# Will this change to a Trainium2 kernel pass its check?

The kernel runs 3 model parts in a row (loftr, wavlm, wan) on the 8 cores of one Trainium2 chip. It is written with Tile and Bass and kept as a source tree under src/, which a build step joins into one file. The check builds it, runs it in the instruction-level simulator with the race detector on, and compares the outputs with a reference. The source before the change passes.

## The change

~~~diff
--- a/src/common/stream.py
+++ b/src/common/stream.py
@@ -24,10 +24,10 @@
         lane.up(engine.dma_start(out=dst, in_=src), 16)
         lane.holds(holds, at=lane.n)
         return lane, lane.n
-    def halves(self, key, dst, w, parts=2):
+    def halves(self, key, dst, w, parts=2, only=None):
         src = weight_view(w)
         kt = src.shape[1]
-        for i in range(parts):
+        for i in range(parts) if only is None else [only]:
             rows = slice(i * kt // parts, (i + 1) * kt // parts)
             self.at[(*key, i)] = self.load(dst[:, rows, :], src[:, rows, :], dst)
 def weight_view(w):
--- a/src/loftr/front.py
+++ b/src/loftr/front.py
@@ -26,9 +26,9 @@
     s.small.up(nc.scalar.dma_start(out=t["l_bv"][0:1, :], in_=ins["loftr_b_v"].unsqueeze(0)), 16)
     s.small.holds(t["l_bias"], t["l_bv"], t["l_vrows"])
     s.rows.holds(t["l_vrows"])
-def later_loads(s, t, ins, names):
+def later_loads(s, t, ins, names, only=None):
     for name in names:
-        s.halves(("l", name), t["l_w" + name.lstrip("m")], ins["loftr_w_" + name])
+        s.halves(("l", name), t["l_w" + name.lstrip("m")], ins["loftr_w_" + name], only=only)
 def tokens_in(h, s, k, t):
     nc, pe, dve = h.nc, h.pe, h.dve
     bank = h.bank[0]
--- a/src/schedule.py
+++ b/src/schedule.py
@@ -43,13 +43,15 @@
     x.scatter((l["l_got"][:, :], l["l_send"][:, :]), pattern=ROWS)
     with s.block(h, "stream_loftr_o", gate=l["l_got"]):
         loftr_front.later_loads(s, l, ins, ("o",))
+        loftr_front.later_loads(s, l, ins, ("mup",), only=0)
     loftr.queries(h, k, l)
     loftr.prefix(h, k, l)
     x.scatter((l["l_pab"][:, :], l["l_pre"][:, :]), pattern=ROWS)
     loftr.inside(h, k, l)
     wan.mem_columns(h, k, n)
     with s.block(h, "stream_wavlm", gate=l["l_pab"], small=[s.late, s.bias]):
-        loftr_front.later_loads(s, l, ins, ("mup", "mdown"))
+        loftr_front.later_loads(s, l, ins, ("mup",), only=1)
+        loftr_front.later_loads(s, l, ins, ("mdown",))
         wavlm_loads.bias_loads(s.bias, nc.sync, w, ins)
         wavlm_loads.loads(s, w, ins, ("k", "v", "q"))
         wavlm_loads.small_loads(h, s.late, nc.sync, k, w, ins)
@@ -58,12 +60,14 @@
     loftr.feed_forward(h, k, l)
     with s.block(h, "stream_wavlm_o"):
         wavlm_loads.loads(s, w, ins, ("o",))
+        wan_loads.slot_columns(h, s, n, ins)
     wavlm.project(h, s, k, w, l["l_y"], l["l_y"][:, :, 0:NA])
     window(x, w)
     loftr.rows_out(h, k, l)
     wan.keep_warm(h, k, 10)
+    wavlm.attention(h, k, w)
     wavlm.vector_table(h, k, w)
-    wavlm.attention(h, k, w, l["l_y"], l["l_y"][:, :, 0:NA])
+    wavlm.close_attention(h, k, w, l["l_y"], l["l_y"][:, :, 0:NA])
     with s.block(h, "stream_mod", gate=w["w_vn"], small=[s.late]):
         wan_loads.late_small(h, s.late, nc.sync, n, ins)
         wan_loads.mod_columns(s, n, ins, 0)
@@ -74,9 +78,8 @@
     wan.modulation(h, k, n)
     x.gather((n["n_modg"][:, :].rearrange("p (r c) -> p r c", r=8), n["n_msend"][:, :]), stream="mod")
     y0.send(x, l["l_ynat"], w["w_xg1"][:, :, :, :])
-    with s.block(h, "stream_slots", gate=w["w_xg1"]):
-        wan_loads.slot_columns(h, s, n, ins)
-        wan_loads.square(s, n, ins, "cq", range(0, 1))
+    with s.block(h, "stream_cq0", gate=w["w_xg1"]):
+        wan_loads.square(s, n, ins, "cq", range(0, 2))
     wavlm.feed_forward(h, k, w)
     x.scatter(*((flat(w[f"w_parts{c}"]), flat(w[f"w_part{c}"])) for c in range(2)))
     wan.rope_tables(h, k, n)
@@ -84,14 +87,14 @@
     wan.fold(h, n, range(0, 3))
     wan.keep_warm(h, k, 8)
     with s.block(h, "stream_cq2", gate=w["w_parts1"]):
-        wan_loads.square(s, n, ins, "cq", range(1, 2))
+        wan_loads.square(s, n, ins, "cq", range(2, 4))
     wavlm.finish(h, k, w)
     wan.input_norm(h, k, n, w)
     x.gather((flat(n["n_ng"]), flat3(n["n_wn"])))
     wan.fold(h, n, range(3, 6))
     wan.keep_warm(h, k, 12)
-    with s.block(h, "stream_cq3", gate=n["n_ng"]):
-        wan_loads.square(s, n, ins, "cq", range(2, 4))
+    with s.block(h, "stream_o", gate=n["n_ng"]):
+        wan_loads.square(s, n, ins, "o", range(0, 3))
     wan.queries_keys(h, k, n)
     x.gather((n["n_sg"][:, :], n["n_srow"][:, :]), pattern="R p f -> S (R p) f")
     x.after(n["n_sg"][:, :])
@@ -101,7 +104,8 @@
     wan.keep_warm(h, k, 6, bank=5)
     x.settle("quiet")
     with s.block(h, "stream_co", gate=n["n_sg"]):
-        wan_loads.square(s, n, ins, "o", range(0, 4))
+        wan_loads.square(s, n, ins, "o", range(3, 4))
+        wan_loads.square(s, n, ins, "co", range(0, 3))
     wan.self_attention(h, k, n)
     x.scatter((flat(n["n_recv"]), flat(n["n_send"])))
     wan.normal_keys(h, k, n)
@@ -110,7 +114,7 @@
     wan.zeros(h, n)
     wavlm.rows_out(h, k, w)
     with s.block(h, "stream_last", gate=n["n_recv"]):
-        wan_loads.square(s, n, ins, "co", range(0, 4))
+        wan_loads.square(s, n, ins, "co", range(3, 4))
     wan.token_stages(h, k, n, w)
     with s.block(h, "stream_ffn"):
         wan_loads.feed_forward(s, n, ins)
--- a/src/wavlm/close.py
+++ b/src/wavlm/close.py
@@ -15,8 +15,6 @@
     nc, pe, act, dve = h.nc, h.pe, h.act, h.dve
     bank = h.bank[2]
     matmul.bias_cols(nc, bank[:, 0:384], t["w_bias"][:, 3, :], k["pick64"], 6, N)
-    pe.wait(act, act.n)
-    pe.wait(dve, dve.n)
     done = pe.up(matmul.weight_cols(nc, bank, t["w_wo"], t["w_mixT"], range(KT), 6, N))
     dve.wait(pe, done)
     x1 = dve.up(nc.vector.tensor_tensor(t["w_x1"][:, :, :], bank[:, 0:384].rearrange("p (k n) -> p k n", n=N), x, ALU.add))
--- a/src/wavlm/layer.py
+++ b/src/wavlm/layer.py
@@ -21,16 +21,20 @@
         h.nc.gpsimd.memset(k["rows2"][:, :], 0.0)
         h.pool.up(h.nc.gpsimd.memset(t["w_qbd"][:, :, :, :], 0.0))
         h.pool.holds(t["w_qbd"], k["rows2"])
-def attention(h, k, t, src, view):
+def attention(h, k, t):
     with h.section("wavlm_attend"):
-        used = [*h.bank[0:5], *h.bank[6:8]]
         attend.window_attention(h, k, t)
+        h.pe.holds(*_names(t, "kg", "qbd", "pos", "p", "vn", "pT"), k["ident"], k["flip"], *h.bank[0:5])
+        h.act.holds(*_names(t, "p", "pT", "neg", "sum", "mixT"), *h.bank[0:5])
+        h.dve.holds(*_names(t, "p", "pT", "neg", "sum", "mixT"), *h.bank[0:5])
+def close_attention(h, k, t, src, view):
+    with h.section("wavlm_close"):
+        used = [h.bank[2], *h.bank[6:8]]
         close.project(h, k, t, view)
         h.table(GELU)
-        h.pe.holds(*_names(t, "kg", "qbd", "pos", "p", "vn", "pT", "mixT", "wo", "bias", "x1b", "sq"), *used)
-        h.pe.holds(*(k[n] for n in ("ident", "flip", "pick64", "ones")))
-        h.act.holds(*_names(t, "p", "pT", "neg", "sum", "mixT", "x1", "x1b", "c", "sq", "rs", "n"), k["vecs2"], *used)
-        h.dve.holds(*_names(t, "p", "pT", "neg", "sum", "mixT", "x1", "c", "rs", "n"), src, k["vecs2"], *used)
+        h.pe.holds(*_names(t, "mixT", "wo", "bias", "x1b", "sq"), k["pick64"], k["ones"], k["ident"], *used)
+        h.act.holds(*_names(t, "x1", "x1b", "c", "sq", "rs", "n"), k["vecs2"], *used)
+        h.dve.holds(*_names(t, "x1", "c", "rs", "n"), src, k["vecs2"], *used)
 def feed_forward(h, k, t):
     with h.section("wavlm_ffn"):
         bias = k["vecs2"][:, B_UP : B_UP + FF_TILES]
~~~

## Review

The diff moves weight loads between stream blocks in src/schedule.py and splits wavlm.attention from close_attention. This look starts at the hunks themselves: which gates, tiles and exchanges stand around each moved load before the change, and in what order are the blocks issued?

~~~text
$ cat -n src/schedule.py | sed -n '22,101p'
22	def run(tc, ins, outs):
23	    nc = tc.nc
24	    arena = Arena(nc)
25	    h = Hands(tc)
26	    s = Stream(tc)
27	    x = Exchange(tc)
28	    s.small, s.rows, s.late, s.bias = (Lane(tc, None, n) for n in ("small", "rows", "late", "bias"))
29	    k = arena.plan(consts.ROWS)
30	    l, w, n = arena.plan(loftr_plan.ROWS), arena.plan(wavlm_plan.ROWS), arena.plan(wan_plan.ROWS)
31	    ins = {name: v[:] for name, v in ins.items()}
32	    ins["table"] = nc.inline_tensor(consts.table_data(), name="table_in")[:, :]
33	    ins["percore"] = nc.inline_tensor(consts.per_core_data().reshape(8 * 128, consts.PER_CORE), name="percore_in")[:, :]
34	    y0, y1 = Rows(nc, "y0_all", NA + NB, BF16), Rows(nc, "y1_all", NA, BF16)
35	    loftr.opening(h, s, k, l, ins)
36	    with s.block(h, "stream_loftr", small=[s.late, s.bias]):
37	        wan_loads.mem_rows(s, n, ins)
38	        wan_loads.cross_columns(s, n, ins)
39	        wan_loads.bias_rows(s.late, nc.sync, n, ins)
40	        for rows in (y0, y1):
41	            rows.clear(s.bias, nc.sync, k["zero"])
42	    wavlm.zeros(h, k, w)
43	    x.scatter((l["l_got"][:, :], l["l_send"][:, :]), pattern=ROWS)
44	    with s.block(h, "stream_loftr_o", gate=l["l_got"]):
45	        loftr_front.later_loads(s, l, ins, ("o",))
46	    loftr.queries(h, k, l)
47	    loftr.prefix(h, k, l)
48	    x.scatter((l["l_pab"][:, :], l["l_pre"][:, :]), pattern=ROWS)
49	    loftr.inside(h, k, l)
50	    wan.mem_columns(h, k, n)
51	    with s.block(h, "stream_wavlm", gate=l["l_pab"], small=[s.late, s.bias]):
52	        loftr_front.later_loads(s, l, ins, ("mup", "mdown"))
53	        wavlm_loads.bias_loads(s.bias, nc.sync, w, ins)
54	        wavlm_loads.loads(s, w, ins, ("k", "v", "q"))
55	        wavlm_loads.small_loads(h, s.late, nc.sync, k, w, ins)
56	        wan_loads.vector_rows(h, s.late, nc.sync, k["rows2"], ins)
57	    loftr.closing(h, k, l, n)
58	    loftr.feed_forward(h, k, l)
59	    with s.block(h, "stream_wavlm_o"):
60	        wavlm_loads.loads(s, w, ins, ("o",))
61	    wavlm.project(h, s, k, w, l["l_y"], l["l_y"][:, :, 0:NA])
62	    window(x, w)
63	    loftr.rows_out(h, k, l)
64	    wan.keep_warm(h, k, 10)
65	    wavlm.vector_table(h, k, w)
66	    wavlm.attention(h, k, w, l["l_y"], l["l_y"][:, :, 0:NA])
67	    with s.block(h, "stream_mod", gate=w["w_vn"], small=[s.late]):
68	        wan_loads.late_small(h, s.late, nc.sync, n, ins)
69	        wan_loads.mod_columns(s, n, ins, 0)
70	        wan_loads.mod_columns(s, n, ins, 1)
71	        wavlm_loads.ffn_loads(s, w, ins)
72	    x.gather(*((flat(w[f"w_xg{c}"]), flat3(w[f"w_nb{c}"])) for c in range(2)))
73	    wan.cond(h, k, n)
74	    wan.modulation(h, k, n)
75	    x.gather((n["n_modg"][:, :].rearrange("p (r c) -> p r c", r=8), n["n_msend"][:, :]), stream="mod")
76	    y0.send(x, l["l_ynat"], w["w_xg1"][:, :, :, :])
77	    with s.block(h, "stream_slots", gate=w["w_xg1"]):
78	        wan_loads.slot_columns(h, s, n, ins)
79	        wan_loads.square(s, n, ins, "cq", range(0, 1))
80	    wavlm.feed_forward(h, k, w)
81	    x.scatter(*((flat(w[f"w_parts{c}"]), flat(w[f"w_part{c}"])) for c in range(2)))
82	    wan.rope_tables(h, k, n)
83	    wan.spread(h, k, n)
84	    wan.fold(h, n, range(0, 3))
85	    wan.keep_warm(h, k, 8)
86	    with s.block(h, "stream_cq2", gate=w["w_parts1"]):
87	        wan_loads.square(s, n, ins, "cq", range(1, 2))
88	    wavlm.finish(h, k, w)
89	    wan.input_norm(h, k, n, w)
90	    x.gather((flat(n["n_ng"]), flat3(n["n_wn"])))
91	    wan.fold(h, n, range(3, 6))
92	    wan.keep_warm(h, k, 12)
93	    with s.block(h, "stream_cq3", gate=n["n_ng"]):
94	        wan_loads.square(s, n, ins, "cq", range(2, 4))
95	    wan.queries_keys(h, k, n)
96	    x.gather((n["n_sg"][:, :], n["n_srow"][:, :]), pattern="R p f -> S (R p) f")
97	    x.after(n["n_sg"][:, :])
98	    x.gather((n["n_kv2g"][:, :, :, :, :].rearrange("p t a r c -> p (t a) r c"), flat(n["n_kvs2"], "p t a c -> p (t a) c")),
99	             pattern="R p j c -> S p j R c", stream="quiet")
100	    wan.values_rope(h, k, n)
101	    wan.keep_warm(h, k, 6, bank=5)
~~~

Lines 43-101 show stream blocks with a gate tile, except stream_wavlm_o at line 59, and lines 29-30 place the k, l, w and n tiles by arena.plan from ROWS lists. Hazards opened: bytes of slot, cq, o, co or mup tiles shared with live tiles; lane counts; PE, Activation and Vector order in the split attention. Where are these lists and the Arena, and who defines square, slot_columns and vector_table?

~~~text
$ grep -rnE '^ROWS|wan_plan|wavlm_plan|loftr_plan|class Arena|class Stream|class Lane|class Hands|def (square|slot_columns|vector_table|holds|wait|block|later_loads|window_attention|keep_warm|project|loads|window|section|table)\b|n_c?w?(cq|co|slot)|n_sq' src
src/wan/tokens.py:47:    pe.holds(*(t[f"n_wcq{q}"] for q in range(4)), at=done[1])
src/wan/tokens.py:51:        sq = act.up(nc.scalar.activation(t["n_sq"][:, 6 * b : 6 * b + 6, :], tiles(bank), ACT.Square))
src/wan/tokens.py:55:            ins = nc.tensor.matmul(total, lhsT=k["ones"][:, :], rhs=t["n_sq"][:, kk, :], start=kk == 0, stop=kk == KT - 1)
src/wan/tokens.py:110:        banks=(h.bank[6], h.bank[7]), c=t["n_c"][:, :, :], sq=t["n_sq"][:, :, :], rs=t["n_rs"][:, :],
src/wan/config.py:9:ROWS_USED = 87
src/wan/layer.py:9:    with h.section("wan_cond"):
src/wan/layer.py:18:def keep_warm(h, k, count, bank=7):
src/wan/crosskv.py:21:def project(h, k, t, banks):
src/wan/plan.py:2:ROWS = [
src/wan/plan.py:5:    *((f"n_wcq{q}", [128, 3, 1536], BF16, "W1", 36864 + 9216 * q) for q in range(4)),
src/wan/plan.py:6:    *((f"n_wco{q}", [128, 3, 1536], BF16, "W2", 9216 * q) for q in range(4)),
src/wan/plan.py:40:    ("n_sqr", [128, 2, 512], BF16, "AC", 7168),
src/wan/plan.py:64:    ("n_sq", [128, 12, 64], BF16, "AC", 13824),
src/wan/loads.py:12:    up(rows[COND : COND + 12, :], ins["wan_cond"].rearrange("o (n p) -> (o n) p", p=128))
src/wan/loads.py:33:def slot_columns(h, s, t, ins):
src/wan/loads.py:38:def square(s, t, ins, name, parts):
src/wan/qkv.py:6:def project(h, k, t):
src/wan/qkv.py:14:        sq = t["n_sqr"][:, order.index(slot) % 2, 0 : WIDTH[slot]]
src/wan/qkv.py:39:        squares[slot] = act.up(nc.scalar.activation(t["n_sqr"][:, i % 2, 0:n], out, ACT.Square, bias=t["n_bslot"][:, slot : slot + 1]))
src/wavlm/layer.py:8:def project(h, s, k, t, src, view):
src/wavlm/layer.py:14:def vector_table(h, k, t):
src/wavlm/close.py:14:def project(h, k, t, x):
src/wavlm/plan.py:2:ROWS = [
src/wavlm/exchange.py:1:def window(x, t):
src/wavlm/attend.py:5:def window_attention(h, k, t):
src/wavlm/qkv.py:6:def loads(s, t, ins, names):
src/wavlm/qkv.py:30:def project(h, s, k, t, x):
src/schedule.py:9:from src.loftr import plan as loftr_plan
src/schedule.py:13:from src.wan import plan as wan_plan
src/schedule.py:15:from src.wavlm import plan as wavlm_plan
src/schedule.py:30:    l, w, n = arena.plan(loftr_plan.ROWS), arena.plan(wavlm_plan.ROWS), arena.plan(wan_plan.ROWS)
src/common/arena.py:11:class Arena:
src/common/stream.py:4:class Stream:
src/common/stream.py:11:    def block(self, h, name, gate=None, small=()):
src/common/lanes.py:3:class Lane:
src/common/lanes.py:13:    def wait(self, lane, count):
src/common/lanes.py:16:    def holds(self, *tensors, at=None):
src/common/lanes.py:18:class Hands:
src/common/lanes.py:34:    def table(self, name):
src/common/lanes.py:37:    def section(self, name, extra=()):
(47 lines in all)
~~~

The grep showed n_wcq in W1 and n_wco in W2 at src/wan/plan.py lines 5-6, while Arena stands in src/common/arena.py and Stream in src/common/stream.py. This look opens that plan: which regions and offsets hold the slot, cq, o and co tiles, and which named tiles lie beside them?

~~~text
$ cat -n src/wan/plan.py | sed -n '1,80p'
1	from src.common.arena import BF16, F32
2	ROWS = [
3	    ("n_wmod", [128, 12, 1152], BF16, "W1", 36864),
4	    *((f"n_wo{q}", [128, 3, 1536], BF16, "W1", 9216 * q) for q in range(4)),
5	    *((f"n_wcq{q}", [128, 3, 1536], BF16, "W1", 36864 + 9216 * q) for q in range(4)),
6	    *((f"n_wco{q}", [128, 3, 1536], BF16, "W2", 9216 * q) for q in range(4)),
7	    ("n_wup", [128, 12, 560], BF16, "W1", 0),
8	    ("n_wdown", [112, 5, 1536], BF16, "W1", 13440),
9	    *((f"n_hg{c}", [128, 8, 3, 64], BF16, "W1", 36864 + 3072 * c) for c in range(4)),
10	    *((f"n_part{c}", [128, 8, 3, 64], BF16, "W1", 49152 + 3072 * c) for c in range(4)),
11	    *((f"n_parts{c}", [128, 8, 3, 64], BF16, "W1", 61440 + 3072 * c) for c in range(4)),
12	    ("n_raw", [128, 12, 3, 256], BF16, "W1", 0),
13	    ("n_wckv", [128, 12, 384], BF16, "WM", 18432),
14	    ("n_wf", [128, 6, 6, 128], BF16, "WF", 0),
15	    ("n_mem", [128, 2, 1536], BF16, "W2", 36864),
16	    ("n_memT", [128, 12, 256], BF16, "W2", 27648),
17	    ("n_junk", [128, 1536], BF16, "AC", 33472),
18	    ("n_junk32", [128, 2, 3, 128], F32, "W2", 30720),
19	    ("n_kvs2", [128, 2, 2, 192], BF16, "W1", 18432),
20	    ("n_kv2g", [128, 2, 2, 8, 192], BF16, "WM", 0),
21	    ("n_k2T", [128, 12, 256], BF16, "WM", 12288),
22	    ("n_modg", [128, 72], F32, "CK", 15456),
23	    ("n_mods", [128, 72], F32, "CK", 15744),
24	    ("n_sc", [128, 12], BF16, "CK", 16032),
25	    ("n_mod0", [128, 12], BF16, "CK", 16064),
26	    ("n_bslot", [128, 8], F32, "CK", 16096),
27	    ("n_btmp", [128, 6], F32, "CK", 16320),
28	    ("n_msend", [128, 9], F32, "CK", 16160),
29	    ("n_gg", [128, 12], F32, "CK", 16224),
30	    ("n_r2", [128, 2], F32, "CK", 16288),
31	    ("n_bias", [12, 4, 128], BF16, "CK", 7264),
32	    ("n_bckv", [1, 384], BF16, "CK", 5152),
33	    ("n_wn", [128, 6, 64], BF16, "AC", 29888),
34	    ("n_ng", [128, 8, 6, 64], BF16, "W2", 18432),
35	    ("n_csn", [128, 12, 64], BF16, "W1", 64512),
36	    ("n_dup", [128, 12, 128], BF16, "W2", 24576),
37	    ("n_cs", [128, 2, 768], BF16, "WM", 24576),
38	    ("n_kq", [128, 1792], BF16, "AC", 0),
39	    ("n_rot", [128, 1792], BF16, "AC", 3584),
40	    ("n_sqr", [128, 2, 512], BF16, "AC", 7168),
41	    ("n_t1", [128, 2, 512], BF16, "AC", 9216),
42	    ("n_t2", [128, 2, 512], BF16, "AC", 33472),
43	    ("n_rk", [128, 512], F32, "AC", 11264),
44	    ("n_p", [128, 3, 512], BF16, "AC", 13312),
45	    ("n_v", [128, 4, 256], BF16, "AC", 16384),
46	    ("n_pT", [128, 4, 768], BF16, "WM", 18432),
47	    ("n_srow", [1, 1024], BF16, "AC", 25280),
48	    ("n_sg", [8, 1024], BF16, "AC", 31424),
49	    ("n_neg", [128, 6], F32, "AC", 23296),
50	    ("n_tot", [128, 6], F32, "AC", 23328),
51	    ("n_rq", [128, 6], F32, "AC", 23360),
52	    ("n_send", [128, 8, 2, 64], BF16, "AC", 18432),
53	    ("n_recv", [128, 8, 2, 64], BF16, "AC", 20480),
54	    ("n_mixB", [128, 4, 64], BF16, "AC", 22784),
55	    ("n_x2", [128, 12, 64], F32, "W2", 36864),
56	    ("n_x2b", [128, 12, 64], BF16, "W2", 39936),
57	    ("n_x3", [128, 12, 64], F32, "W2", 41472),
58	    ("n_x3b", [128, 12, 64], BF16, "W2", 44544),
59	    ("n_q2p", [128, 6, 4, 64], BF16, "AC", 0),
60	    ("n_p2", [128, 6, 256], BF16, "AC", 3072),
61	    ("n_pT2", [128, 12, 128], BF16, "AC", 6144),
62	    ("n_cmix", [128, 12, 64], BF16, "AC", 9216),
63	    ("n_c", [128, 12, 64], F32, "AC", 10752),
64	    ("n_sq", [128, 12, 64], BF16, "AC", 13824),
65	    ("n_n", [128, 12, 64], BF16, "AC", 15360),
66	    *((f"n_h3{c}", [128, 3, 64], BF16, "AC", 16896 + 384 * c) for c in range(4)),
67	    ("n_rs", [128, 64], F32, "AC", 22528),
68	    ("n_hid", [112, 5, 512], BF16, "WM", 18432),
69	    ("n_y", [128, 12, 64], BF16, "AC", 0),
70	    ("n_ynat0", [64, 768], BF16, "AC", 3072),
71	    ("n_ynat1", [64, 768], BF16, "AC", 4608),
72	    ("n_yall0", [64, 8, 768], BF16, "WM", 0),
73	    ("n_yall1", [64, 8, 768], BF16, "AC", 6144),
74	]
~~~

The plan above shows the regions and offsets of the wan weight tiles. This look follows the region names W1 and W2 from src/wan/plan.py lines 5-6: which tiles anywhere in src/ carry a W region, and at what offsets?

~~~text
$ grep -rnE '"W[0-9A-Z]*"' src
src/wan/plan.py:3:    ("n_wmod", [128, 12, 1152], BF16, "W1", 36864),
src/wan/plan.py:4:    *((f"n_wo{q}", [128, 3, 1536], BF16, "W1", 9216 * q) for q in range(4)),
src/wan/plan.py:5:    *((f"n_wcq{q}", [128, 3, 1536], BF16, "W1", 36864 + 9216 * q) for q in range(4)),
src/wan/plan.py:6:    *((f"n_wco{q}", [128, 3, 1536], BF16, "W2", 9216 * q) for q in range(4)),
src/wan/plan.py:7:    ("n_wup", [128, 12, 560], BF16, "W1", 0),
src/wan/plan.py:8:    ("n_wdown", [112, 5, 1536], BF16, "W1", 13440),
src/wan/plan.py:9:    *((f"n_hg{c}", [128, 8, 3, 64], BF16, "W1", 36864 + 3072 * c) for c in range(4)),
src/wan/plan.py:10:    *((f"n_part{c}", [128, 8, 3, 64], BF16, "W1", 49152 + 3072 * c) for c in range(4)),
src/wan/plan.py:11:    *((f"n_parts{c}", [128, 8, 3, 64], BF16, "W1", 61440 + 3072 * c) for c in range(4)),
src/wan/plan.py:12:    ("n_raw", [128, 12, 3, 256], BF16, "W1", 0),
src/wan/plan.py:13:    ("n_wckv", [128, 12, 384], BF16, "WM", 18432),
src/wan/plan.py:14:    ("n_wf", [128, 6, 6, 128], BF16, "WF", 0),
src/wan/plan.py:15:    ("n_mem", [128, 2, 1536], BF16, "W2", 36864),
src/wan/plan.py:16:    ("n_memT", [128, 12, 256], BF16, "W2", 27648),
src/wan/plan.py:18:    ("n_junk32", [128, 2, 3, 128], F32, "W2", 30720),
src/wan/plan.py:19:    ("n_kvs2", [128, 2, 2, 192], BF16, "W1", 18432),
src/wan/plan.py:20:    ("n_kv2g", [128, 2, 2, 8, 192], BF16, "WM", 0),
src/wan/plan.py:21:    ("n_k2T", [128, 12, 256], BF16, "WM", 12288),
src/wan/plan.py:34:    ("n_ng", [128, 8, 6, 64], BF16, "W2", 18432),
src/wan/plan.py:35:    ("n_csn", [128, 12, 64], BF16, "W1", 64512),
src/wan/plan.py:36:    ("n_dup", [128, 12, 128], BF16, "W2", 24576),
src/wan/plan.py:37:    ("n_cs", [128, 2, 768], BF16, "WM", 24576),
src/wan/plan.py:46:    ("n_pT", [128, 4, 768], BF16, "WM", 18432),
src/wan/plan.py:55:    ("n_x2", [128, 12, 64], F32, "W2", 36864),
src/wan/plan.py:56:    ("n_x2b", [128, 12, 64], BF16, "W2", 39936),
src/wan/plan.py:57:    ("n_x3", [128, 12, 64], F32, "W2", 41472),
src/wan/plan.py:58:    ("n_x3b", [128, 12, 64], BF16, "W2", 44544),
src/wan/plan.py:68:    ("n_hid", [112, 5, 512], BF16, "WM", 18432),
src/wan/plan.py:72:    ("n_yall0", [64, 8, 768], BF16, "WM", 0),
src/wavlm/plan.py:3:    ("w_wk", [128, 6, 768], BF16, "W2", 0),
src/wavlm/plan.py:4:    ("w_wv", [128, 6, 768], BF16, "W2", 9216),
src/wavlm/plan.py:5:    ("w_wq", [128, 6, 768], BF16, "W2", 18432),
src/wavlm/plan.py:6:    ("w_wo", [128, 6, 768], BF16, "W2", 27648),
src/wavlm/plan.py:7:    ("w_wup", [128, 6, 384], BF16, "W2", 36864),
src/wavlm/plan.py:8:    ("w_wdown", [128, 3, 768], BF16, "W2", 41472),
src/wavlm/plan.py:13:    ("w_pos", [128, 6, 256], BF16, "WF", 0),
src/wavlm/plan.py:14:    ("w_qbd", [128, 6, 2, 64], BF16, "WF", 3072),
src/wavlm/plan.py:15:    ("w_vn", [128, 2, 768], BF16, "WF", 4608),
src/wavlm/plan.py:30:    *((f"w_xg{c}", [128, 8, 3, 64], BF16, "W2", 3072 * c) for c in range(2)),
src/wavlm/plan.py:31:    *((f"w_part{c}", [128, 8, 3, 64], BF16, "W2", 6144 + 3072 * c) for c in range(2)),
(52 lines in all)
~~~

The plan places n_kvs2 at W1 18432 inside n_wo2, n_csn at W1 64512 where n_wcq3 begins, n_raw at W1 0, and n_ng and n_dup in W2 beneath n_wco2. The region list was cut at 40 lines. Following those names: where are these tiles written, read and held?

~~~text
$ grep -rnE 'n_kvs2|n_csn|n_raw|n_dup|n_wo\b|n_wo\{|n_wcq\{|n_wco\{|n_ng"|n_kv2g|n_memT|n_junk32' src
src/wan/tokens.py:34:    pe.holds(*(t[f"n_wo{q}"] for q in range(4)), t["n_recv"], at=done[1])
src/wan/tokens.py:47:    pe.holds(*(t[f"n_wcq{q}"] for q in range(4)), at=done[1])
src/wan/tokens.py:84:                v = t["n_kv2g"][:, rt, 1, :, :].rearrange("p r c -> p (r c)")
src/wan/layer.py:26:        h.act.holds(t["n_memT"], h.bank[1])
src/wan/layer.py:27:        h.dve.holds(t["n_memT"], h.bank[0], h.bank[2])
src/wan/layer.py:36:        h.pe.holds(t["n_kv2g"], k["ident"], *h.bank[0:3])
src/wan/layer.py:52:        h.pe.holds(t["n_dup"], k["ident"], *h.bank[4:6])
src/wan/crosskv.py:19:        have = lane.up(copy(t["n_memT"][:, b * 4 : b * 4 + 4, :], view.rearrange("p (k r) -> p k r", r=256)))
src/wan/crosskv.py:28:            ins = nc.tensor.matmul(out, lhsT=t["n_memT"][:, kk, tt * 128 : tt * 128 + 128], rhs=t["n_wckv"][:, kk, :], start=False, stop=kk == 11)
src/wan/crosskv.py:36:        lane.holds(t["n_kvs2"], at=lane.up(copy(t["n_kvs2"][:, tt, :, :], bank[:, 0:384].rearrange("p (a c) -> p a c", a=2))))
src/wan/crosskv.py:38:    return t["n_kv2g"][:, tt, 0, :, :].rearrange("p r c -> p (r c)")
src/wan/rope.py:6:    out = t["n_dup"][:, :, :].rearrange("p a (i u) -> p a i u", u=2)
src/wan/rope.py:7:    dup = dve.up(nc.vector.tensor_copy(out, t["n_csn"][:, :, :].unsqueeze(3).to_broadcast([128, 12, 64, 2])))
src/wan/rope.py:12:            ins = nc.tensor.transpose(view[:, i * 128 : i * 128 + 128], t["n_dup"][:, b * 6 + i, :], k["ident"][:, :])
src/wan/plan.py:4:    *((f"n_wo{q}", [128, 3, 1536], BF16, "W1", 9216 * q) for q in range(4)),
src/wan/plan.py:5:    *((f"n_wcq{q}", [128, 3, 1536], BF16, "W1", 36864 + 9216 * q) for q in range(4)),
src/wan/plan.py:6:    *((f"n_wco{q}", [128, 3, 1536], BF16, "W2", 9216 * q) for q in range(4)),
src/wan/plan.py:12:    ("n_raw", [128, 12, 3, 256], BF16, "W1", 0),
src/wan/plan.py:16:    ("n_memT", [128, 12, 256], BF16, "W2", 27648),
src/wan/plan.py:18:    ("n_junk32", [128, 2, 3, 128], F32, "W2", 30720),
src/wan/plan.py:19:    ("n_kvs2", [128, 2, 2, 192], BF16, "W1", 18432),
src/wan/plan.py:20:    ("n_kv2g", [128, 2, 2, 8, 192], BF16, "WM", 0),
src/wan/plan.py:34:    ("n_ng", [128, 8, 6, 64], BF16, "W2", 18432),
src/wan/plan.py:35:    ("n_csn", [128, 12, 64], BF16, "W1", 64512),
src/wan/plan.py:36:    ("n_dup", [128, 12, 128], BF16, "W2", 24576),
src/wan/mod.py:36:                bank[:, i : i + 1], lhsT=t["n_raw"][:, kk, i // 2, (i % 2) * 128 : (i % 2) * 128 + 128],
src/wan/mod.py:59:            low = t["n_raw"][:, 6 + kk, :, bass.ds(at[0], 128)]
src/wan/mod.py:60:            top = t["n_raw"][:, kk, :, bass.ds(at[1], 128)]
src/wan/mod.py:61:            tmp = t["n_junk32"][:, slot, :, :]
src/wan/loads.py:37:        s.load(t["n_raw"][:, :, i, :], weight_view(ins["wan_" + name])[:, :, bass.ds(first * 128, 256)], t["n_raw"])
src/wan/loads.py:55:        lane.up(engine.dma_start(out=t["n_csn"][:, i * 6 : i * 6 + 4, :], in_=src), 16)
src/wan/loads.py:56:        lane.up(engine.dma_start(out=t["n_csn"][:, i * 6 + 4 : i * 6 + 6, :], in_=src[:, bass.ds(half * 2, 2), :]), 16)
src/wan/loads.py:57:    lane.holds(t["n_bias"], t["n_csn"])
src/wan/qkv.py:8:    ng, wf = t["n_ng"], t["n_wf"]
src/wan/qkv.py:60:                    out, lhsT=t["n_ng"][:, r, kk, :], rhs=t["n_wf"][:, kk, VA : VA + 2, :], start=kk == 0, stop=kk == 5,
src/schedule.py:90:    x.gather((flat(n["n_ng"]), flat3(n["n_wn"])))
src/schedule.py:93:    with s.block(h, "stream_cq3", gate=n["n_ng"]):
src/schedule.py:98:    x.gather((n["n_kv2g"][:, :, :, :, :].rearrange("p t a r c -> p (t a) r c"), flat(n["n_kvs2"], "p t a c -> p (t a) c")),
src/loftr/layer.py:69:        h.pe.holds(*_names(t, "mix", "mixT", "x1b", "sq", "wo", "bias"), n["n_memT"], n["n_wckv"], n["n_bckv"], *h.bank[1:6])
~~~

The tile plan was shown to overlap n_wo2 with n_kvs2 and n_wcq3 with n_csn by offsets. This look opens src/common/arena.py, named by the earlier grep: does the arena let two live tiles share bytes?

~~~text
$ cat -n src/common/arena.py | sed -n '1,60p'
1	from concourse import mybir
2	BF16, F32 = mybir.dt.bfloat16, mybir.dt.float32
3	SIZES = dict(W1=73728, W2=46080, WM=27648, WF=9216, CK=16384, AC=38912)
4	def region_starts():
5	    at, out = 0, {}
6	    for name, size in SIZES.items():
7	        out[name] = at
8	        at += size
9	    return out, at
10	STARTS, TOTAL = region_starts()
11	class Arena:
12	    def __init__(self, nc):
13	        self.nc = nc
14	        self.base = -(-nc.sbuf_base // 32) * 32
15	        self.fence = nc.alloc_sbuf_tensor("arena", [128, TOTAL], mybir.dt.uint8, align_bytes=32)
16	        self.placed = {}
17	    def place(self, name, shape, dtype, region, offset=0):
18	        size = mybir.dt.size(dtype)
19	        for n in shape[1:]:
20	            size *= n
21	        assert offset % 32 == 0 and offset + size <= SIZES[region], (name, offset, size, region)
22	        t = self.nc.alloc_sbuf_tensor_at(name, list(shape), dtype, offset=self.base + STARTS[region] + offset)
23	        self.placed[name] = t
24	        return t
25	    def plan(self, rows):
26	        return {name: self.place(name, shape, dtype, region, offset) for name, shape, dtype, region, offset in rows}
~~~

The classes Lane and Hands start at lines 3 and 18 of src/common/lanes.py, as the grep showed. This look opens that file for the holds calls which the diff splits and moves: what does holds do to a tile, and what do up and wait put on the engine?

~~~text
$ cat -n src/common/lanes.py | sed -n '1,70p'
1	from contextlib import contextmanager
2	LN_EXP, GELU = "natural_log_exp_and_others", "gelu_apprx_tanh_and_others"
3	class Lane:
4	    def __init__(self, tc, engine, name):
5	        self.e, self.sem, self.n, self.held = engine, tc.alloc_semaphore(name), 0, []
6	    def up(self, ins, by=1):
7	        ins.then_inc(self.sem, by)
8	        self.n += by
9	        return self.n
10	    def then(self, ins):
11	        self.wait(self, self.up(ins))
12	        return self.n
13	    def wait(self, lane, count):
14	        if count:
15	            self.e.wait_ge(lane.sem, count)
16	    def holds(self, *tensors, at=None):
17	        self.held.append((at, [t[:] for t in tensors]))
18	class Hands:
19	    def __init__(self, tc):
20	        self.tc, self.nc = tc, tc.nc
21	        nc = tc.nc
22	        self.pe, self.act, self.dve, self.pool = (
23	            Lane(tc, e, n) for e, n in ((nc.tensor, "pe"), (nc.scalar, "act"), (nc.vector, "dve"), (nc.gpsimd, "pool"))
24	        )
25	        self.sp = Lane(tc, nc.sync, "sp")
26	        self.lanes = [self.pe, self.act, self.dve, self.pool, self.sp]
27	        self._me = {}
28	        self.bank = [nc.alloc_psum_tensor(f"bank{i}", [128, 512]) for i in range(8)]
29	    def me(self, engine):
30	        key = str(engine.engine)
31	        if key not in self._me:
32	            self._me[key] = engine.partition_id()
33	        return self._me[key]
34	    def table(self, name):
35	        self.nc.scalar.preload_act_table_set(name)
36	    @contextmanager
37	    def section(self, name, extra=()):
38	        done = {}
39	        lanes = [*self.lanes, *extra]
40	        for lane in lanes:
41	            lane.n, lane.held = 0, []
42	        with self.tc.tile_critical(name=name, done=done):
43	            yield
44	            for lane in lanes:
45	                assert lane.n or not lane.held, f"{name}: {lane.sem} holds tensors but never counts"
46	                if lane.n:
47	                    done[(lane.sem, lane.n)] = []
48	                for at, tensors in lane.held:
49	                    done.setdefault((lane.sem, at or lane.n), []).extend(tensors)
~~~

The arena places tiles by fixed offset with no liveness, and holds lists tensors in the done map of the critical section. The n_kvs2 source at src/schedule.py line 98 and n_wo2 now loaded at the cq3 block share W1 18432. Following s.block: what do all its lines do with tiles and gates?

~~~text
$ grep -rnE . src/common/stream.py
1:from contextlib import contextmanager
2:from src.common.lanes import Lane
3:RING = 12
4:class Stream:
5:    def __init__(self, tc):
6:        self.tc = tc
7:        self.ring = [Lane(tc, tc.nc.sync, f"ring{i}") for i in range(RING)]
8:        self.turn = 0
9:        self.at = {}
10:    @contextmanager
11:    def block(self, h, name, gate=None, small=()):
12:        with h.section(name, [*self.ring, *small]):
13:            if gate is not None:
14:                sp = self.tc.nc.sync
15:                h.sp.up(sp.keepalive_nop([sp.lower_ap(gate[:])]))
16:                h.sp.holds(gate)
17:            yield
18:    def load(self, dst, src, holds, engine=None):
19:        lane = self.ring[self.turn % RING]
20:        self.turn += 1
21:        engine = engine or self.tc.nc.sync
22:        if lane.n:
23:            engine.wait_ge(lane.sem, lane.n)
24:        lane.up(engine.dma_start(out=dst, in_=src), 16)
25:        lane.holds(holds, at=lane.n)
26:        return lane, lane.n
27:    def halves(self, key, dst, w, parts=2):
28:        src = weight_view(w)
29:        kt = src.shape[1]
30:        for i in range(parts):
31:            rows = slice(i * kt // parts, (i + 1) * kt // parts)
32:            self.at[(*key, i)] = self.load(dst[:, rows, :], src[:, rows, :], dst)
33:def weight_view(w):
34:    return w.rearrange("(k p) n -> p k n", p=128)
~~~

Lines 11-26 of src/common/stream.py showed that a gate is held by one keepalive nop on SP and each load holds its tile at a ring count. The exchange code was not in that file. From x.gather and square in src/schedule.py: where do their definitions stand, who calls crosskv.project, and where is Stream.at read?

~~~text
$ grep -rnE 'class Exchange|def (gather|scatter|settle|after|_\w+|square|closing|attention)\(|crosskv\.project|s\.at\b|n_w"? ?\+|f"n_w?\{name\}|tile_critical|collective|tc\.[a-z_]+\(' src
src/wan/tokens.py:10:    return lambda k: t[f"n_w{name}{k // 3}"][:, k % 3, :]
src/wan/layer.py:6:def _names(t, *ns):
src/wan/crosskv.py:37:def _rows(t, tt):
src/wan/loads.py:38:def square(s, t, ins, name, parts):
src/wan/loads.py:41:        s.load(t[f"n_w{name}{q}"][:, :, :], src[:, 3 * q : 3 * q + 3, :], t[f"n_w{name}{q}"])
src/wan/selfatt.py:25:def attention(h, k, t, keys, rq):
src/wavlm/layer.py:6:def _names(t, *names):
src/wavlm/layer.py:24:def attention(h, k, t, src, view):
src/wavlm/close.py:7:def _norm(h, k, t, x, xb, count, gain, bias, out):
src/schedule.py:120:    with tc.issue_after(gate.ins):
src/common/arena.py:12:    def __init__(self, nc):
src/common/stream.py:5:    def __init__(self, tc):
src/common/lanes.py:4:    def __init__(self, tc, engine, name):
src/common/lanes.py:5:        self.e, self.sem, self.n, self.held = engine, tc.alloc_semaphore(name), 0, []
src/common/lanes.py:19:    def __init__(self, tc):
src/common/lanes.py:42:        with self.tc.tile_critical(name=name, done=done):
src/common/root.py:2:    def __init__(self, nc, name, rows, dtype):
src/common/direct.py:22:            cc.wait_inc(sent, count, acquire_for_writing=[src for _, src in parcels(rank)], block_collective=True)
src/common/matmul.py:38:def square(h, *, banks, w, x, bias, pick, ready, n=64):
src/common/exchange.py:6:class Exchange:
src/common/exchange.py:7:    def __init__(self, tc):
src/common/exchange.py:9:    def settle(self, stream=None):
src/common/exchange.py:12:            cc.wait_inc(slot, count, acquire_for_writing=sources, block_collective=True)
src/common/exchange.py:13:    def _take(self, slots, stream):
src/common/exchange.py:18:    def _sends(self, pairs, stream=None, **how):
src/common/exchange.py:22:                stack.enter_context(tc.issue_after(self.last))
src/common/exchange.py:25:            cc = stack.enter_context(tc.collective(replica_groups=ALL, shared_outs=outs, sems=len(pairs) + 1, stream=stream))
src/common/exchange.py:36:    def gather(self, *pairs, pattern=GATHER, stream=None):
src/common/exchange.py:38:    def scatter(self, *pairs, pattern=SCATTER):
src/common/exchange.py:40:    def after(self, arrived):
src/common/exchange.py:42:        with self.tc.issue_after(self.last):
src/common/exchange.py:49:                stack.enter_context(tc.issue_after(self.last))
src/common/exchange.py:51:            cc = stack.enter_context(tc.collective(
src/loftr/layer.py:6:def _names(t, *names):
src/loftr/layer.py:18:        h.dve.wait(*s.at["eye"])
src/loftr/layer.py:21:        h.pool.wait(*s.at["eye"])
src/loftr/layer.py:24:            h.pool.wait(*s.at[name])
src/loftr/layer.py:60:def closing(h, k, t, n):
src/loftr/layer.py:66:        close.second_norm(h, k, t, x1b, lambda: counts.extend(crosskv.project(h, k, n, banks)))
src/loftr/front.py:14:    s.at["eye"] = s.load(k["eye"][:, :], ins["table"][:, 0:128], k["eye"])
(45 lines in all)
~~~

The grep showed crosskv.project called from loftr closing at src/loftr/layer.py line 66, square loading n_w tiles by q at src/wan/loads.py lines 38-41, and Exchange at src/common/exchange.py line 6. Following x.gather there: when is a source such as n_kvs2 read, and do settle and after move that read earlier than its place?

~~~text
$ cat -n src/common/exchange.py | sed -n '1,65p'
1	from contextlib import ExitStack
2	from src.common.direct import send_all
3	ALL = [list(range(8))]
4	RING = 8
5	GATHER, SCATTER, ROWS = "R p f -> S p R f", "R p S f -> S p R f", "R (S p) f -> S (R p) f"
6	class Exchange:
7	    def __init__(self, tc):
8	        self.tc, self.last, self.open, self.taken = tc, None, {}, 0
9	    def settle(self, stream=None):
10	        if stream in self.open:
11	            cc, slot, count, sources, _ = self.open.pop(stream)
12	            cc.wait_inc(slot, count, acquire_for_writing=sources, block_collective=True)
13	    def _take(self, slots, stream):
14	        self.settle(stream)
15	        self.taken += slots
16	        for other in [o for o, sends in self.open.items() if self.taken - sends[-1] > RING]:
17	            self.settle(other)
18	    def _sends(self, pairs, stream=None, **how):
19	        tc = self.tc
20	        with ExitStack() as stack:
21	            if self.last is not None:
22	                stack.enter_context(tc.issue_after(self.last))
23	            self._take(len(pairs) + 1, stream)
24	            outs = [dst for dst, _ in pairs]
25	            cc = stack.enter_context(tc.collective(replica_groups=ALL, shared_outs=outs, sems=len(pairs) + 1, stream=stream))
26	            *slots, sent = cc.sems
27	            incs = [
28	                cc.remote_dma_broadcast_einops(dst, src, remote_sem=got, local_sem=sent, **how)
29	                for got, (dst, src) in zip(slots, pairs)
30	            ]
31	            for got, inc, (dst, _) in zip(slots, incs, pairs):
32	                cc.wait_inc(got, inc, acquire=[dst])
33	            own = tc.nc.gpsimd.remote_dma_broadcast_local_sem_inc * len(pairs)
34	            self.open[stream] = (cc, sent, own, [src for _, src in pairs], self.taken - len(pairs) - 1)
35	            self.last = cc.last_trigger.ins
36	    def gather(self, *pairs, pattern=GATHER, stream=None):
37	        self._sends(pairs, stream=stream, repeat=pattern)
38	    def scatter(self, *pairs, pattern=SCATTER):
39	        self._sends(pairs, rearrange=pattern)
40	    def after(self, arrived):
41	        pool = self.tc.nc.gpsimd
42	        with self.tc.issue_after(self.last):
43	            gate = pool.keepalive_nop([pool.lower_ap(arrived)])
44	        self.last = gate.ins
45	    def direct(self, outs, parcels, targets, stream):
46	        tc = self.tc
47	        with ExitStack() as stack:
48	            if self.last is not None:
49	                stack.enter_context(tc.issue_after(self.last))
50	            self._take(len(outs) + 1, stream)
51	            cc = stack.enter_context(tc.collective(
52	                replica_groups=ALL, shared_outs=outs, sems=len(outs) + 1, stream=stream, alternate_barrier_sems=True))
53	            send_all(tc, cc, parcels, targets, outs)
54	    def finish(self):
55	        for stream in list(self.open):
56	            self.settle(stream)
~~~

Lines 18-37 of src/common/exchange.py issue the read of the source at the gather's own place, after self.last. Open: does an overlap of two named tensors end as a checked stale read or otherwise? Which lib lines speak of reads of overwritten or unwritten memory?

~~~text
$ grep -rnE 'another tensor|overwritten|unwritten|uninitiali[sz]ed|stale|belongs to|last writer|different tensor|clobber' lib/concourse
(library or docs, not printed)
~~~

The lines that this grep showed hold no rule for bytes replaced by another named tensor. The question stays open for n_kvs2 and n_wo2 from src/wan/plan.py. Do the docs state how reads of overlapping tensors are checked?

~~~text
$ grep -rnE 'alloc_sbuf_tensor_at|overlap.*(tensor|alloc|byte)|other tensor|another'"'"'s|another tensor|uninitiali[sz]ed|last wrote|wrote (it|them) through|stale' docs
(library or docs, not printed)
~~~

No printed line states how the simulator checks SBUF bytes replaced by another tensor. Does the run stop where the gather reads n_kvs2 after n_wo2 was loaded over it?

## Verdict

1. The change loads n_wo0 to n_wo2 in the block at src/schedule.py line 93, gated by n_ng. Before, n_wo was loaded after x.settle("quiet"), behind the n_sg gate.
2. src/wan/plan.py line 4 puts n_wo2 at W1 18432 to 27648 (9216 * 2, length 3 * 1536 * 2). Line 19 puts n_kvs2 at 18432 to 19968 (2 * 2 * 192 * 2 bytes). src/common/arena.py lines 17-26 place by offset and check no liveness.
3. src/wan/crosskv.py line 36 writes n_kvs2. The gather reads it at src/schedule.py line 98, after the new load. src/common/exchange.py lines 18-34 issue that read at its own place, and settle came after it in the old order.
4. A race seems unlikely: the gather likely waits for the load listed ahead of it, then reads bytes last written through n_wo2. Lines 90-98 show no wait of the load on the later gather, so a cycle is unlikely.
5. Other hazards: n_wcq3 meets n_csn at W1 64512, whose reader at src/wan/rope.py line 7 likely precedes the moved load. Open, unread: the loftr offsets for mup and the early n_raw, the split attention's PE waits, and later W2 readers under n_wco.
6. The n_kvs2 overwrite weighs most. A bad read is likely; wrong values is the alternative, since the checking lines were not found.

Forecast: bad read.

## The check

~~~text
tile_stack_loftr_wavlm_wan.py: 40 modules, 2027 lines
E   concourse.bass_interp.WorkerFailure: Worker process crashed during simulation: 1 (exit code 1), 2 (exit code 1), 3 (exit code 1), 4 (exit code 1), 6 (exit code 1), 7 (exit code 1), 8 (exit code 1)
E   Worker 1 raised RuntimeError: Attempt to read data for sbuf tensor timed_kernel/n_kvs2_218 (id: 131) accessed memory that's potentially conflicting with
E     - timed_kernel/n_wo2_187 (debug: Some(OpDebugInfo(OpDebugInfoData { op_name: None, tensorizer_id: None, filename: Some("tile_stack_loftr_wavlm_wan.py"), lineno: Some(25), bass_funcname: Some("common_arena__Arena.place"), kernel_name: Some("test_tile_stack_loftr_wavlm_wan:timed_kernel"), 
E    [len(self.mem_ids) = 188]
E   caused by RuntimeError: in instruction I-3693: OpDebugInfo(OpDebugInfoData { op_name: None, tensorizer_id: None, filename: Some("tile_stack_loftr_wavlm_wan.py"), lineno: Some(87), bass_funcname: Some("common_exchange__Exchange._sends"), kernel_name: Some("test_tile_stack_loftr_wavlm_wan:timed_kernel"), 
E   (The other workers' errors are in this exception's `raised`, and on stderr.)
1 failed
~~~

## Finding the cause

The output answers yes: worker 1 stops at the gather's read of n_kvs2 on bytes last written through n_wo2. One cure that keeps three early o loads is to choose parts off W1 18432. Following square from src/schedule.py to src/wan/loads.py: does it take any sequence of parts, and does slot_columns fill n_raw only?

~~~text
$ cat -n src/wan/loads.py | sed -n '28,60p'
28	        s.load(t["n_wckv"][:, :, i * 192 : i * 192 + 192], weight_view(ins["wan_" + name]), t["n_wckv"])
29	def mod_columns(s, t, ins, part):
30	    src = weight_view(ins["wan_w_mod"])
31	    rows = slice(6 * part, 6 * part + 6)
32	    s.load(t["n_wmod"][:, rows, :], src[:, rows, :], t["n_wmod"])
33	def slot_columns(h, s, t, ins):
34	    me = h.me(h.nc.sync)
35	    first = (me // 2) * 3 + me % 2
36	    for i, name in enumerate(("w_q", "w_k", "w_v")):
37	        s.load(t["n_raw"][:, :, i, :], weight_view(ins["wan_" + name])[:, :, bass.ds(first * 128, 256)], t["n_raw"])
38	def square(s, t, ins, name, parts):
39	    src = weight_view(ins["wan_w_" + name])
40	    for q in parts:
41	        s.load(t[f"n_w{name}{q}"][:, :, :], src[:, 3 * q : 3 * q + 3, :], t[f"n_w{name}{q}"])
42	def feed_forward(s, t, ins):
43	    s.load(t["n_wup"][:, :, :], weight_view(ins["wan_w_up"]), t["n_wup"])
44	    s.load(t["n_wdown"][:, :, :], ins["wan_w_down"].rearrange("(k p) n -> p k n", p=112), t["n_wdown"])
45	def bias_rows(lane, engine, t, ins):
46	    for i, name in enumerate(("b_ck", "b_cv")):
47	        lane.up(engine.dma_start(out=t["n_bckv"][0:1, i * 192 : i * 192 + 192], in_=ins["wan_" + name].unsqueeze(0)), 16)
48	    lane.holds(t["n_bckv"])
49	def late_small(h, lane, engine, t, ins):
50	    for i, name in enumerate(("b_o", "b_cq", "b_co", "b_down")):
51	        lane.up(engine.dma_start(out=t["n_bias"][:, i, :], in_=ins["wan_" + name].rearrange("(n p) -> n p", p=128)), 16)
52	    half = h.me(engine) % 2
53	    for i, name in enumerate(("cos", "sin")):
54	        src = ins["wan_" + name].rearrange("(a p) d -> p a d", p=128)
55	        lane.up(engine.dma_start(out=t["n_csn"][:, i * 6 : i * 6 + 4, :], in_=src), 16)
56	        lane.up(engine.dma_start(out=t["n_csn"][:, i * 6 + 4 : i * 6 + 6, :], in_=src[:, bass.ds(half * 2, 2), :]), 16)
57	    lane.holds(t["n_bias"], t["n_csn"])
~~~

The message settles that n_wo2 overwrote n_kvs2 at W1 18432. Placing part 3 early instead uses W1 27648 to 36864, so its tenants matter. The wan plan was printed whole, and the W rows of the wavlm plan up to the cut of the region listing; the loftr plan, imported at src/schedule.py line 9, was not printed: which tiles does it place in W1 and W2?

~~~text
$ cat -n src/loftr/plan.py | sed -n '1,60p'
1	from src.common.arena import BF16, F32
2	ROWS = [
3	    ("l_wk", [128, 6, 768], BF16, "W1", 0),
4	    ("l_wv", [128, 6, 768], BF16, "W1", 9216),
5	    ("l_wq", [128, 6, 768], BF16, "W1", 18432),
6	    ("l_wo", [128, 6, 768], BF16, "W1", 27648),
7	    ("l_wup", [128, 6, 1536], BF16, "W1", 36864),
8	    ("l_wdown", [128, 12, 768], BF16, "W1", 55296),
9	    ("l_bias", [12, 5, 128], BF16, "CK", 7264),
10	    ("l_bv", [1, 768], BF16, "CK", 8544),
11	    ("l_vrows", [128, 128], BF16, "CK", 10080),
12	    ("l_xrow", [80, 768], BF16, "AC", 1856),
13	    ("l_xT", [128, 6, 80], BF16, "AC", 3392),
14	    ("l_c", [128, 6, 80], F32, "AC", 4352),
15	    ("l_sq", [128, 6, 80], BF16, "AC", 6272),
16	    ("l_rs", [128, 80], F32, "AC", 7232),
17	    ("l_n", [128, 6, 80], BF16, "AC", 7552),
18	    ("l_h", [128, 6, 80], BF16, "AC", 8512),
19	    ("l_kT", [128, 6, 80], BF16, "AC", 9472),
20	    ("l_e1", [128, 480], F32, "AC", 10432),
21	    ("l_e2", [128, 480], F32, "AC", 12352),
22	    ("l_qa", [128, 12, 128], BF16, "WM", 0),
23	    ("l_qb", [128, 12, 128], BF16, "WM", 3072),
24	    ("l_v1", [80, 12, 65], BF16, "AC", 16192),
25	    ("l_knat", [80, 768], BF16, "AC", 17760),
26	    ("l_send", [128, 780], BF16, "AC", 19296),
27	    ("l_got", [128, 780], BF16, "AC", 26496),
28	    ("l_pre", [128, 780], BF16, "AC", 28064),
29	    ("l_pab", [128, 780], BF16, "AC", 29632),
30	    ("l_sm", [80, 12, 128], BF16, "WM", 6144),
31	    ("l_x1", [128, 6, 80], F32, "AC", 36864),
32	    ("l_mix", [80, 768], BF16, "AC", 10432),
33	    ("l_mixT", [128, 6, 80], BF16, "AC", 12352),
34	    ("l_x1b", [128, 6, 80], BF16, "AC", 17760),
35	    ("l_hid", [128, 12, 80], BF16, "AC", 20864),
36	    ("l_y", [128, 6, 80], BF16, "AC", 22784),
37	    ("l_ynat", [80, 768], BF16, "AC", 23744),
38	]
~~~

The earlier listing of W regions was cut at 40 lines and ended among the tiles of src/wavlm/plan.py. Does src/wavlm/plan.py place a tile in W1 27648 to 36864, or one in W2 0 to 27648?

~~~text
$ cat -n src/wavlm/plan.py | sed -n '1,60p'
1	from src.common.arena import BF16, F32
2	ROWS = [
3	    ("w_wk", [128, 6, 768], BF16, "W2", 0),
4	    ("w_wv", [128, 6, 768], BF16, "W2", 9216),
5	    ("w_wq", [128, 6, 768], BF16, "W2", 18432),
6	    ("w_wo", [128, 6, 768], BF16, "W2", 27648),
7	    ("w_wup", [128, 6, 384], BF16, "W2", 36864),
8	    ("w_wdown", [128, 3, 768], BF16, "W2", 41472),
9	    ("w_bias", [6, 5, 128], BF16, "CK", 10336),
10	    ("w_bv", [1, 768], BF16, "CK", 11616),
11	    ("w_mixT", [128, 6, 64], BF16, "CK", 13152),
12	    ("w_vs", [64, 768], BF16, "CK", 13920),
13	    ("w_pos", [128, 6, 256], BF16, "WF", 0),
14	    ("w_qbd", [128, 6, 2, 64], BF16, "WF", 3072),
15	    ("w_vn", [128, 2, 768], BF16, "WF", 4608),
16	    ("w_kg", [128, 4, 6, 64], BF16, "AC", 12288),
17	    ("w_ks", [128, 6, 64], BF16, "AC", 18432),
18	    ("w_neg", [128, 6], F32, "AC", 19200),
19	    ("w_sum", [128, 6], F32, "AC", 19232),
20	    ("w_x1", [128, 6, 64], F32, "AC", 19456),
21	    ("w_x1b", [128, 6, 64], BF16, "AC", 20992),
22	    ("w_rs", [128, 64], F32, "AC", 21760),
23	    ("w_sq", [128, 6, 64], BF16, "AC", 22016),
24	    ("w_p", [128, 6, 256], BF16, "AC", 25280),
25	    ("w_pT", [128, 12, 128], BF16, "AC", 28352),
26	    ("w_c", [128, 6, 64], F32, "AC", 31424),
27	    ("w_n", [128, 6, 64], F32, "AC", 32960),
28	    *((f"w_nb{c}", [128, 3, 64], BF16, "AC", 34496 + 384 * c) for c in range(2)),
29	    ("w_hid", [128, 3, 512], BF16, "AC", 35264),
30	    *((f"w_xg{c}", [128, 8, 3, 64], BF16, "W2", 3072 * c) for c in range(2)),
31	    *((f"w_part{c}", [128, 8, 3, 64], BF16, "W2", 6144 + 3072 * c) for c in range(2)),
32	    *((f"w_parts{c}", [128, 8, 3, 64], BF16, "W2", 12288 + 3072 * c) for c in range(2)),
33	    ("w_x2", [128, 6, 64], F32, "AC", 25280),
34	    ("w_x2b", [128, 6, 64], BF16, "AC", 26816),
35	    ("w_y", [128, 6, 64], BF16, "AC", 27584),
36	    ("w_ynat", [64, 768], BF16, "AC", 28352),
37	]
~~~

Past line 101, src/schedule.py was shown before the verdict only in the hunks of the diff and in one line of a grep, line 120, and the file is now the changed one. Following the moved o and co loads: what do the lines from the cq3 block, now stream_o, to the last token stage hold?

~~~text
$ cat -n src/schedule.py | sed -n '76,135p'
76	    x.gather(*((flat(w[f"w_xg{c}"]), flat3(w[f"w_nb{c}"])) for c in range(2)))
77	    wan.cond(h, k, n)
78	    wan.modulation(h, k, n)
79	    x.gather((n["n_modg"][:, :].rearrange("p (r c) -> p r c", r=8), n["n_msend"][:, :]), stream="mod")
80	    y0.send(x, l["l_ynat"], w["w_xg1"][:, :, :, :])
81	    with s.block(h, "stream_cq0", gate=w["w_xg1"]):
82	        wan_loads.square(s, n, ins, "cq", range(0, 2))
83	    wavlm.feed_forward(h, k, w)
84	    x.scatter(*((flat(w[f"w_parts{c}"]), flat(w[f"w_part{c}"])) for c in range(2)))
85	    wan.rope_tables(h, k, n)
86	    wan.spread(h, k, n)
87	    wan.fold(h, n, range(0, 3))
88	    wan.keep_warm(h, k, 8)
89	    with s.block(h, "stream_cq2", gate=w["w_parts1"]):
90	        wan_loads.square(s, n, ins, "cq", range(2, 4))
91	    wavlm.finish(h, k, w)
92	    wan.input_norm(h, k, n, w)
93	    x.gather((flat(n["n_ng"]), flat3(n["n_wn"])))
94	    wan.fold(h, n, range(3, 6))
95	    wan.keep_warm(h, k, 12)
96	    with s.block(h, "stream_o", gate=n["n_ng"]):
97	        wan_loads.square(s, n, ins, "o", range(0, 3))
98	    wan.queries_keys(h, k, n)
99	    x.gather((n["n_sg"][:, :], n["n_srow"][:, :]), pattern="R p f -> S (R p) f")
100	    x.after(n["n_sg"][:, :])
101	    x.gather((n["n_kv2g"][:, :, :, :, :].rearrange("p t a r c -> p (t a) r c"), flat(n["n_kvs2"], "p t a c -> p (t a) c")),
102	             pattern="R p j c -> S p j R c", stream="quiet")
103	    wan.values_rope(h, k, n)
104	    wan.keep_warm(h, k, 6, bank=5)
105	    x.settle("quiet")
106	    with s.block(h, "stream_co", gate=n["n_sg"]):
107	        wan_loads.square(s, n, ins, "o", range(3, 4))
108	        wan_loads.square(s, n, ins, "co", range(0, 3))
109	    wan.self_attention(h, k, n)
110	    x.scatter((flat(n["n_recv"]), flat(n["n_send"])))
111	    wan.normal_keys(h, k, n)
112	    wan.turn_keys(h, k, n)
113	    wan.keep_warm(h, k, 3)
114	    wan.zeros(h, n)
115	    wavlm.rows_out(h, k, w)
116	    with s.block(h, "stream_last", gate=n["n_recv"]):
117	        wan_loads.square(s, n, ins, "co", range(3, 4))
118	    wan.token_stages(h, k, n, w)
119	    with s.block(h, "stream_ffn"):
120	        wan_loads.feed_forward(s, n, ins)
121	    x.gather(*((flat(n[f"n_hg{c}"]), flat3(n[f"n_h3{c}"])) for c in range(4)))
122	    y1.send(x, w["w_ynat"], n["n_hg3"][:, :, :, :])
123	    gate = nc.sync.keepalive_nop([nc.sync.lower_ap(n["n_hg3"][:, :, :, :])])
124	    with tc.issue_after(gate.ins):
125	        y0.store(nc.sync, outs[0][0 : 8 * NA, :], 0, NA)
126	        y0.store(nc.sync, outs[0][8 * NA :, :], NA, NB)
127	        y1.store(nc.sync, outs[1][:, :])
128	    wan.keep_warm(h, k, 10)
129	    x.settle()
130	    wan.feed_forward(h, k, n)
131	    x.scatter(*((flat(n[f"n_parts{c}"]), flat(n[f"n_part{c}"])) for c in range(4)))
132	    wan.finish(h, k, n)
133	    yall = [n[f"n_yall{b}"] for b in range(2)]
134	    x.direct([y[:, :, :] for y in yall], lambda rank: [(y[:, rank, :], n[f"n_ynat{b}"][:, :]) for b, y in enumerate(yall)],
135	             lambda rank: [0], "root")
~~~

The printed lines show this much: square takes any sequence of parts; l_wo is the loftr tile at W1 27648, wavlm's rows place no tile in W1, and line 105 settles the quiet gather before stream_co. Does loading parts 0, 1 and 3 of o early and part 2 after the settle pass the check?

The message names a read of n_kvs2 by Exchange._sends on bytes last written through n_wo2. src/wan/plan.py lines 4 and 19 place n_wo2 at W1 18432 (9216 * 2) and n_kvs2 at W1 18432. src/wan/crosskv.py line 36 fills n_kvs2, and the quiet gather at src/schedule.py lines 101-102 sends it. The change's line 97, square "o" range(0, 3) in stream_o, loads n_wo2 before that gather, where the old order loaded all of o after x.settle("quiet"). Part 3 starts at W1 27648 (9216 * 3) and ends at 36864, clear of n_kvs2; the printed plans show l_wo there earlier. So part 3 can take the early place of part 2, and part 2 the place after the settle, with three early loads kept.

~~~diff
--- a/src/schedule.py
+++ b/src/schedule.py
@@ -94,7 +94,7 @@
     wan.fold(h, n, range(3, 6))
     wan.keep_warm(h, k, 12)
     with s.block(h, "stream_o", gate=n["n_ng"]):
-        wan_loads.square(s, n, ins, "o", range(0, 3))
+        wan_loads.square(s, n, ins, "o", (0, 1, 3))
     wan.queries_keys(h, k, n)
     x.gather((n["n_sg"][:, :], n["n_srow"][:, :]), pattern="R p f -> S (R p) f")
     x.after(n["n_sg"][:, :])
@@ -104,7 +104,7 @@
     wan.keep_warm(h, k, 6, bank=5)
     x.settle("quiet")
     with s.block(h, "stream_co", gate=n["n_sg"]):
-        wan_loads.square(s, n, ins, "o", range(3, 4))
+        wan_loads.square(s, n, ins, "o", range(2, 3))
         wan_loads.square(s, n, ins, "co", range(0, 3))
     wan.self_attention(h, k, n)
     x.scatter((flat(n["n_recv"]), flat(n["n_send"])))
~~~

The read of n_kvs2 should no longer meet bytes of n_wo2, since part 2 is loaded after the quiet gather has settled. The check likely passes; the moved mup, slot and co loads and the split attention were not all followed and remain the likeliest source of another error.

~~~text
tile_stack_loftr_wavlm_wan.py: 40 modules, 2027 lines
Relative error of output 0 in the simulator: 3.018e-03
Relative error of output 1 in the simulator: 8.437e-03
Relative error of output 2 in the simulator: 8.072e-03
1 passed
~~~

The fix was run again with one part left out at a time (lines of the changed kernel):
- src/schedule.py:97: needed; without it: E   concourse.bass_interp.WorkerFailure: Worker process crashed during simulation: 1 (exit code 1), 2 (exit code 1), 3 (exit code 1), 4 (exit code 1), 5 (exit code 1), 7 (exit code 1), 8 (exit code 1)
- src/schedule.py:107: needed; without it: E   concourse.bass_interp.WorkerFailure: Worker process crashed during simulation: 1 (exit code 1), 2 (exit code 1), 3 (exit code 1), 4 (exit code 1), 5 (exit code 1), 6 (exit code 1), 7 (exit code 1)

## Why

src/wan/plan.py lines 4 and 19 start n_wo2 (9216 * 2) and n_kvs2 at the same W1 offset, 18432. src/wan/crosskv.py line 36 fills n_kvs2, and the quiet gather sends it. The change listed the load of n_wo2 in stream_o, ahead of that gather. Its run stopped in Exchange._sends: the read of n_kvs2 met bytes last written through n_wo2. The patch only exchanged parts 2 and 3 of o between stream_o and stream_co, and the check passed; part 3 starts at W1 27648, past n_kvs2, which ends at 19968. In these runs, loading n_wo2 in stream_o, ahead of the gather of n_kvs2, failed, while loading it after x.settle("quiet") held, in the source before the change and in the version that passed.

Read before the verdict: src/schedule.py:22-101, src/wan/plan.py:1-80, src/common/arena.py:1-60, src/common/lanes.py:1-70, src/common/exchange.py:1-65.
